# Will this change to a Trainium2 kernel pass its check?

The kernel runs 4 model parts in a row (deberta, vae, musicgen, opt350) on the 8 cores of one Trainium2 chip. It is written with Tile and Bass and kept as a source tree under src/, which a build step joins into one file. The check builds it, runs it in the instruction-level simulator with the race detector on, and compares the outputs with a reference. The source before the change passes.

## The change

~~~diff
--- a/src/schedule.py
+++ b/src/schedule.py
@@ -63,10 +63,11 @@
         embed.keys_of_memory(k, m)
         k.stream.hold(e.norms[1].got[:])
         opt350.load(k, o, "q", "k", "v", "o")
-    def fourth():
-        k.stream.hold(e.got_v[:])
+    def third():
+        opt_attention.turn_keys(k, o)
+        k.stream.hold(e.got_x[:])
         opt350.load(k, o, "up")
-    return first, second, lambda: opt_attention.turn_keys(k, o), fourth
+    return first, second, third
 def last_stores(k, m, e, only):
     vae_attention.store_output(k, e, only)
     musicgen.store_output(k, m)
--- a/src/vae/attention.py
+++ b/src/vae/attention.py
@@ -14,93 +14,87 @@
             if a == KB - 1:
                 s.pe.up(mm)
     return [s.pe.n - KB + 1 + m for m in range(KB)]
-def keep_biased(k, s, out, banks, bias, at):
+def keep(k, s, out, banks, at, scale=None, bias=None):
     steps = []
     for m in range(KB):
-        ps, b = k.arena.bank(banks[m])[:, 0:MINE], k.vp.col(bias, m)
+        ps = k.arena.bank(banks[m])[:, 0:MINE]
+        a, b = (t[:, m:m + 1] if t is not None else None for t in (scale, bias))
         e = s.act if m % 2 == 0 else s.dve
         e.after(s.pe, at[m])
         if m % 2 == 0:
-            e.up(k.nc.scalar.activation(out[:, m, :], ps, ACT.Identity, bias=b))
+            more = {key: value for key, value in (("scale", a), ("bias", b)) if value is not None}
+            e.up(k.nc.scalar.activation(out[:, m, :], ps, ACT.Identity, **more))
+        elif a is None or b is None:
+            e.up(k.nc.vector.tensor_scalar(out[:, m, :], ps, b if a is None else a, None, ALU.add if a is None else ALU.mult))
         else:
-            e.up(k.nc.vector.tensor_scalar(out[:, m, :], ps, b, None, ALU.add))
+            e.up(k.nc.vector.tensor_scalar(out[:, m, :], ps, a, b, ALU.mult, ALU.add))
         steps.append((e, e.n))
     return steps
-def keys(k, v, half):
+def turn_weights(k, v):
+    nc = k.nc
+    with k.sections.open("v_turn_weights") as s:
+        for half, (bank, e) in enumerate(((0, s.act), (1, s.dve))):
+            ps = k.arena.bank_bf(bank).rearrange("p (m c) -> p m c", m=2)
+            for m in range(2):
+                for a in range(KB):
+                    mm = nc.tensor.transpose(ps[:, m, block(a)], v.w["k"][:, a, block(2 * half + m)], k.consts.eye[:])
+            e.after(s.pe, s.pe.up(mm))
+            copy = nc.scalar.copy if half == 0 else nc.vector.tensor_copy
+            e.up(copy(v.w_kT[:, 2 * half:2 * half + 2, :], ps))
+            e.last(v.w_kT, k.arena.psum)
+        s.pe.last(v.w["k"], k.consts.eye, k.arena.psum)
+def query(k, v):
     nc, g, psum = k.nc, v.norms[2], k.arena.psum
-    with k.sections.open(f"v_keys{half}") as s:
+    with k.sections.open("v_query") as s:
+        keep_warm(k, 6, 4)
+        done = groupnorm.combine(k, s, v, 2, k.vp.span("g_at", KB), k.vp.span("b_at", KB))
+        keep_warm(k, 6, 8)
         ready = []
-        if half == 0:
-            keep_warm(k, 6, 4)
-            done = groupnorm.combine(k, s, v, 2, k.vp.span("g_at", KB), k.vp.span("b_at", KB))
-            keep_warm(k, 6, 8)
-            for b in range(KB):
-                a, c = g.a[:, b:b + 1], g.b[:, b:b + 1]
-                e = s.act if b % 2 == 0 else s.dve
-                e.after(s.dve, done)
-                if b % 2 == 0:
-                    e.up(nc.scalar.activation(v.h3[:, b, :], v.x1[:, b, :], ACT.Identity, bias=c, scale=a))
-                else:
-                    e.up(nc.vector.tensor_scalar(v.h3[:, b, :], v.x1[:, b, :], a, c, ALU.mult, ALU.add))
-                ready.append((e, e.n))
-        for a in range(KB):
-            if ready:
-                s.pe.after(*ready[a])
-            for m in (2 * half, 2 * half + 1):
-                mm = nc.tensor.matmul(k.arena.bank(m)[:, 0:MINE], v.w["k"][:, a, block(m)], v.h3[:, a, :], start=a == 0, stop=a == KB - 1)
-                if a == KB - 1:
-                    s.pe.up(mm)
-        for i, e in enumerate((s.act, s.dve)):
-            m = 2 * half + i
-            ps, b = k.arena.bank(m)[:, 0:MINE], k.vp.col("b_k", m)
-            e.after(s.pe, s.pe.n - 1 + i)
-            if i == 0:
-                e.up(nc.scalar.activation(v.kT[half][:, i, :], ps, ACT.Identity, bias=b))
+        for b in range(KB):
+            a, c = g.a[:, b:b + 1], g.b[:, b:b + 1]
+            e = s.act if b % 2 == 0 else s.dve
+            e.after(s.dve, done)
+            if b % 2 == 0:
+                e.up(nc.scalar.activation(v.h3[:, b, :], v.x1[:, b, :], ACT.Identity, bias=c, scale=a))
             else:
-                e.up(nc.vector.tensor_scalar(v.kT[half][:, i, :], ps, b, None, ALU.add))
-        s.pe.last(v.w["k"], v.h3, psum)
-        s.act.last(v.kT[half], k.vp.cols, psum)
-        s.dve.last(v.kT[half], k.vp.cols, psum)
-        if half == 0:
-            s.pe.last(g.sums, k.consts.all32, k.consts.eye)
-            s.act.last(v.x1, v.h3, g.a, g.b)
-            groupnorm.combined(s, g, v.x1, v.h3)
-def values(k, v):
-    nc = k.nc
-    with k.sections.open("v_values") as s:
-        for a in range(KB):
-            mm = nc.tensor.matmul(k.arena.bank(4), v.h3[:, a, :], v.w["v"][:, a, :], start=a == 0, stop=a == KB - 1)
-        s.act.after(s.pe, s.pe.up(mm))
-        s.act.up(nc.scalar.copy(v.v[:, 0:256], k.arena.bank(4)[:, 0:256]))
-        s.act.up(nc.scalar.copy(v.v[:, 256:512], k.arena.bank(4)[:, 256:512]))
-        s.pe.last(v.h3, v.w["v"], k.arena.psum)
-        s.act.last(v.v, k.arena.psum)
-def queries(k, v):
-    with k.sections.open("v_queries") as s:
-        at = spread_out(k, s, v.w["q"], v.h3, None, range(KB))
-        keep_biased(k, s, v.q, range(KB), "b_q", at)
-        s.pe.up(keep_warm(k, 7, 3))
-        s.pe.last(v.h3, v.w["q"], k.consts.eye, k.arena.psum)
-        for e in (s.act, s.dve):
-            e.last(v.q, k.vp.cols, k.arena.psum)
+                e.up(nc.vector.tensor_scalar(v.h3[:, b, :], v.x1[:, b, :], a, c, ALU.mult, ALU.add))
+            ready.append((e, e.n))
+        at = spread_out(k, s, v.w["q"], v.h3, ready, range(KB))
+        ready = keep(k, s, v.q, range(KB), at, bias=k.vp.span("b_q", KB))
+        at = spread_out(k, s, v.w_kT, v.q, ready, (4, 5, 6, 7))
+        keep(k, s, v.qk, (4, 5, 6, 7), at, scale=g.a)
+        s.pe.last(v.w["q"], v.w_kT, v.h3, v.q, g.sums, k.consts.all32, k.consts.eye, psum)
+        s.act.last(v.x1, v.h3, v.q, v.qk, g.b, k.vp.cols, psum)
+        groupnorm.combined(s, g, v.x1, v.h3, v.q, v.qk, k.vp.cols, psum)
+        s.act.last(g.a)
+def turn_x(k, s, v, first, banks):
+    nc, steps = k.nc, []
+    for i, (bank, e) in enumerate(zip(banks, (s.act, s.dve))):
+        ps = k.arena.bank_bf(bank).rearrange("p (r c) -> p r c", r=2)
+        for r in range(2):
+            for c in range(KB):
+                mm = nc.tensor.transpose(ps[:, r, block(c)], v.got_x[:, first + 2 * i + r, c, :], k.consts.eye[:])
+        e.after(s.pe, s.pe.up(mm))
+        copy = nc.scalar.copy if i == 0 else nc.vector.tensor_copy
+        steps.append((e, e.up(copy(v.xr[:, first + 2 * i:first + 2 * i + 2, :], ps))))
+    return steps
 def attend(k, v):
     nc, bank, psum = k.nc, k.arena.bank, k.arena.psum
     with k.sections.open("v_attend") as s:
         pe, act, dve = s.pe, s.act, s.dve
         top, neg, total, inv = (v.top[:, j:j + 1] for j in range(4))
-        for n, c in ((0, 0), (0, 1), (1, 0), (1, 1)):
-            out = bank(5 + n).rearrange("p (r t) -> p r t", t=MINE)
-            nc.tensor.matmul(out, v.q[:, c, :], v.got_k[0][:, 4 * n:4 * n + 4, c, :], start=c == 0, stop=False)
+        turned = turn_x(k, s, v, 0, (0, 1))
         for n, t in ((0, top), (1, inv)):
             out = bank(5 + n).rearrange("p (r t) -> p r t", t=MINE)
-            for c in (2, 3):
-                mm = nc.tensor.matmul(out, v.q[:, c, :], v.got_k[1][:, 4 * n:4 * n + 4, c - 2, :], start=False, stop=c == 3)
+            for c in range(KB):
+                mm = nc.tensor.matmul(out, v.qk[:, c, :], v.got_x[:, 4 * n:4 * n + 4, c, :], start=c == 0, stop=c == KB - 1)
             dve.after(pe, pe.up(mm))
             dve.up(nc.vector.tensor_reduce(t, bank(5 + n), mybir.AxisListType.X, ALU.max))
-        keep_warm(k, 0, 9)
         dve.after(dve)
         act.after(dve, dve.up(nc.vector.tensor_scalar(neg, top, inv, -SCALE, ALU.max, ALU.mult)))
-        dve.after(act, act.up(nc.scalar.activation(v.p[:], bank(5, 2), ACT.Exp, bias=neg, scale=SCALE, accum_out=total)))
+        exp = act.up(nc.scalar.activation(v.p[:], bank(5, 2), ACT.Exp, bias=neg, scale=SCALE, accum_out=total))
+        turned += turn_x(k, s, v, 4, (2, 3))
+        dve.after(act, exp)
         dve.up(nc.vector.reciprocal(inv, total))
         dve.after(dve)
         for half, b in ((0, 4), (1, 7)):
@@ -110,36 +104,41 @@
             for r in range(4):
                 mm = nc.tensor.transpose(ps[:, r, :], cols[:, block(r)], k.consts.eye[:])
             pe.up(mm)
+        at = pe.n
         for half, b, e in ((0, 4, dve), (1, 7, act)):
-            e.after(pe, pe.n - 1 + half)
+            e.after(pe, at - 1 + half)
             ps = k.arena.bank_bf(b)[:, 0:512].rearrange("p (a t) -> p a t", t=MINE)
             copy = nc.vector.tensor_copy if half == 0 else nc.scalar.copy
             e.up(copy(v.pT[:, 4 * half:4 * half + 4, :], ps))
         for r in range(8):
+            pe.after(*turned[r // 2])
             if r % 4 == 0:
                 pe.after(dve if r == 0 else act)
             for m in range(KB):
-                mm = nc.tensor.matmul(bank(m)[:, 0:MINE], v.got_v[:, r, block(m)], v.pT[:, r, :], start=r == 0, stop=r == 7)
+                mm = nc.tensor.matmul(bank(m)[:, 0:MINE], v.xr[:, r, block(m)], v.pT[:, r, :], start=r == 0, stop=r == 7)
                 if r == 7:
                     pe.up(mm)
-        ready = keep_biased(k, s, v.mix, range(KB), "b_v", [pe.n - KB + 1 + m for m in range(KB)])
-        at = spread_out(k, s, v.w["o"], v.mix, ready, range(4, 8))
+        g, last_four = v.norms[2], [pe.n - KB + 1 + m for m in range(KB)]
+        ready = keep(k, s, v.h3, range(KB), last_four, scale=g.a, bias=g.b)
+        at = spread_out(k, s, v.w["v"], v.h3, ready, range(4, 8))
+        ready = keep(k, s, v.mix, range(4, 8), at, bias=k.vp.span("b_v", KB))
+        at = spread_out(k, s, v.w["o"], v.mix, ready, range(KB))
         for m in range(KB):
             dve.after(pe, at[m])
-            out = nc.vector.scalar_tensor_tensor(v.y1T[:, m, :], bank(4 + m)[:, 0:MINE], k.vp.col("b_o", m), v.x1[:, m, :], ALU.add, ALU.add)
+            out = nc.vector.scalar_tensor_tensor(v.y1T[:, m, :], bank(m)[:, 0:MINE], k.vp.col("b_o", m), v.x1[:, m, :], ALU.add, ALU.add)
             pe.after(dve, dve.up(out))
-            mm = nc.tensor.transpose(k.arena.bank_bf(0)[:, block(m)], v.y1T[:, m, :], k.consts.eye[:])
+            mm = nc.tensor.transpose(k.arena.bank_bf(4)[:, block(m)], v.y1T[:, m, :], k.consts.eye[:])
         whole = pe.up(mm)
         for m in range(KB):
-            mm = nc.tensor.transpose(k.arena.bank_bf(1)[0:64, block(m)], v.y1T[:, m, 1:MINE:2], k.consts.eye[:])
+            mm = nc.tensor.transpose(k.arena.bank_bf(5)[0:64, block(m)], v.y1T[:, m, 1:MINE:2], k.consts.eye[:])
         act.after(pe, pe.up(mm))
-        act.up(nc.scalar.copy(v.odd[:], k.arena.bank_bf(1)[0:64, 0:512]))
+        act.up(nc.scalar.copy(v.odd[:], k.arena.bank_bf(5)[0:64, 0:512]))
         act.last(v.odd)
         act.after(pe, whole)
-        act.up(nc.scalar.copy(v.y1[:], k.arena.bank_bf(0)[:, 0:512]))
-        pe.last(v.q, *v.got_k, v.got_v, v.p, v.pT, v.mix, v.w["o"], v.y1T, k.consts.eye, psum)
-        act.last(v.p, v.top, v.pT, v.mix, v.y1, k.vp.cols, psum)
-        dve.last(v.p, v.top, v.pT, v.mix, v.x1, v.y1T, k.vp.cols, psum)
+        act.up(nc.scalar.copy(v.y1[:], k.arena.bank_bf(4)[:, 0:512]))
+        pe.last(v.qk, v.got_x, v.xr, v.p, v.pT, v.h3, v.mix, v.w["v"], v.w["o"], v.y1T, k.consts.eye, psum)
+        act.last(v.p, v.top, v.pT, v.xr, v.h3, v.mix, v.y1, g.a, g.b, k.vp.cols, psum)
+        dve.last(v.p, v.top, v.pT, v.xr, v.h3, v.mix, v.x1, v.y1T, g.a, g.b, k.vp.cols, psum)
 def home(v):
     return v.home[:], lambda rank: v.home[:, rank, :], v.y1[:]
 def store_output(k, v, only):
--- a/src/vae/conv.py
+++ b/src/vae/conv.py
@@ -81,8 +81,11 @@
         s.dve.after(s.pe)
         s.act.after(s.dve, s.dve.up(k.nc.vector.scalar_tensor_tensor(
             pair(v.x1[:, m, :]), pair(ps), k.vp.col("b_c2c", m), x[:, m], ALU.add, ALU.add, accum_out=g.pay[:, m:m + 1])))
+        s.pool.after(s.dve)
         s.act.up(k.nc.scalar.activation(v.junk[:, 0, m, :], v.x1[:, m, :], ACT.Square, accum_out=g.pay[:, KB + m:KB + m + 1]))
+        s.pool.up(k.nc.gpsimd.tensor_copy(v.x1b[:, m, :], v.x1[:, m, :]))
     def finish(s):
+        s.pool.last(v.x1, v.x1b)
         s.act.last(v.y, v.x1, v.junk, g.pay)
         s.dve.last(y0T, v.x1, g.pay)
     convolve(k, v, 1, runs(v.y[:]), keep, finish)
--- a/src/vae/layer.py
+++ b/src/vae/layer.py
@@ -11,7 +11,7 @@
             k.stream.rows(v.w[n], k.ins["vae_w_" + n][:, :])
 def run(k, v, y0T, beside):
     got = [g.got for g in v.norms]
-    with Exchange(k, [got[0][:], got[1][:], got[2][:], v.got_k[0][:], v.got_k[1][:], v.got_v[:], v.rows[:]], 7) as x:
+    with Exchange(k, [got[0][:], got[1][:], got[2][:], v.got_x[:], v.rows[:]], 5) as x:
         conv.prepare(k, v)
         conv.first_stats(k, v, y0T)
         x.gather(0, got[0][:], v.norms[0].pay[:])
@@ -22,15 +22,10 @@
         beside[1]()
         conv.second(k, v, y0T)
         x.gather(2, got[2][:, :, 0:STATS], v.norms[2].pay[:, 0:STATS])
+        x.gather(3, v.got_x[:].rearrange("p r b t -> p r (b t)"), v.x1b[:].rearrange("p b t -> p (b t)"))
+        attention.turn_weights(k, v)
         beside[2]()
-        for half in range(2):
-            attention.keys(k, v, half)
-            mine, all_ = v.kT[half][:].rearrange("p b t -> p (b t)"), v.got_k[half][:].rearrange("p r b t -> p r (b t)")
-            x.gather(3 + 3 * half, all_, mine, hold=half == 1)
-        attention.values(k, v)
-        x.gather(4, v.got_v[:], v.v[:])
-        beside[3]()
-        attention.queries(k, v)
+        attention.query(k, v)
         attention.attend(k, v)
-        x.hand_over(5, v.rows[:], v.odd[:])
+        x.hand_over(4, v.rows[:], v.odd[:])
 
--- a/src/vae/plan.py
+++ b/src/vae/plan.py
@@ -16,9 +16,10 @@
         self.w_c = [at(f"v_w_c{i}", [128, 3, KB, DIM], BF, o + 12_288 * i) for i in range(2)]
         o += 24_576
         self.w = {n: at(f"v_w_{n}", [128, KB, DIM], BF, o + 4_096 * i) for i, n in enumerate("qkvo")}
+        self.w_kT = at("v_w_kT", [128, KB, DIM], BF, VAE_WEIGHTS)
         o = VAE_WORK
-        self.got_k = [at(f"v_got_k{i}", [128, 8, 2, MINE], BF, o + 4_096 * i) for i in range(2)]
-        self.got_v = at("v_got_v", [128, 8, DIM], BF, o + 8_192)
+        self.got_x = at("v_got_x", [128, 8, KB, MINE], BF, o)
+        self.xr = at("v_xr", [128, 8, DIM], BF, o + 8_192)
         o += 16_384
         self.norms = [Norm(at, n, o + 1_088 * n) for n in range(3)]
         o += 3_264
@@ -35,8 +36,8 @@
         self.q = at("v_q", [128, KB, MINE], BF, o)
         self.h3 = at("v_h3", [128, KB, MINE], BF, o + 1_024)
         o += 2_208
-        self.kT = [at(f"v_kT{i}", [128, 2, MINE], BF, o + 512 * i) for i in range(2)]
-        self.v = at("v_v", [128, DIM], BF, o + 1_024)
+        self.x1b = at("v_x1b", [128, KB, MINE], BF, o)
+        self.qk = at("v_qk", [128, KB, MINE], BF, o + 1_024)
         self.junk = at("v_junk", [128, 2, KB, MINE], BF, o + 2_048)
         self.p = at("v_p", [128, 8 * MINE], BF, o + 2_048)
         self.pT = at("v_pT", [128, 8, MINE], BF, o + 4_096)
~~~

## Review

The diff places v_w_kT at VAE_WEIGHTS and puts v_got_x, v_xr, v_x1b and v_qk over the bytes of removed tiles in src/vae/plan.py. Which offsets and sizes do these tiles get, and which other tiles of that file lie on the same bytes?

~~~text
$ cat -n src/vae/plan.py | sed -n '1,60p'
1	from src.common.arena import BF, F32
2	from src.common.map import EDGES, HOME_1, VAE_WEIGHTS, VAE_WORK
3	from src.vae.config import DIM, KB, MINE, PAY, RUN
4	class Norm:
5	    def __init__(self, at, n, o):
6	        self.pay = at(f"v_pay{n}", [128, PAY], F32, o)
7	        self.got = at(f"v_got{n}", [128, 8, PAY], F32, o + 128)
8	        self.sums = at(f"v_sums{n}", [128, 2 * KB], F32, o + 896)
9	        self.mean = at(f"v_mean{n}", [128, 2, KB], F32, o + 928)
10	        self.t = at(f"v_t{n}", [128, 3, KB], F32, o + 960)
11	        self.a = at(f"v_a{n}", [128, KB], F32, o + 1_024)
12	        self.b = at(f"v_b{n}", [128, KB], F32, o + 1_056)
13	class Plan:
14	    def __init__(self, arena):
15	        at, o = arena.place, VAE_WEIGHTS
16	        self.w_c = [at(f"v_w_c{i}", [128, 3, KB, DIM], BF, o + 12_288 * i) for i in range(2)]
17	        o += 24_576
18	        self.w = {n: at(f"v_w_{n}", [128, KB, DIM], BF, o + 4_096 * i) for i, n in enumerate("qkvo")}
19	        o = VAE_WORK
20	        self.got_k = [at(f"v_got_k{i}", [128, 8, 2, MINE], BF, o + 4_096 * i) for i in range(2)]
21	        self.got_v = at("v_got_v", [128, 8, DIM], BF, o + 8_192)
22	        o += 16_384
23	        self.norms = [Norm(at, n, o + 1_088 * n) for n in range(3)]
24	        o += 3_264
25	        self.h = at("v_h", [128, KB, 2, RUN + 2], BF, o)
26	        self.y = at("v_y", [128, KB, MINE], F32, o + 1_056)
27	        self.x1 = at("v_x1", [128, KB, MINE], F32, o + 3_104)
28	        o += 5_152
29	        self.edge = at("v_edge", [128, 4, 32], F32, EDGES)
30	        self.picked = at("v_picked", [128, KB, 4, 32], F32, o)
31	        self.ends = at("v_ends", [128, KB, 4], F32, o + 2_048)
32	        self.valid = at("v_valid", [128, 4], F32, o + 2_112)
33	        self.b_time = at("v_b_time", [128, KB], F32, o + 2_144)
34	        self.top = at("v_top", [128, 4], F32, o + 2_176)
35	        self.q = at("v_q", [128, KB, MINE], BF, o)
36	        self.h3 = at("v_h3", [128, KB, MINE], BF, o + 1_024)
37	        o += 2_208
38	        self.kT = [at(f"v_kT{i}", [128, 2, MINE], BF, o + 512 * i) for i in range(2)]
39	        self.v = at("v_v", [128, DIM], BF, o + 1_024)
40	        self.junk = at("v_junk", [128, 2, KB, MINE], BF, o + 2_048)
41	        self.p = at("v_p", [128, 8 * MINE], BF, o + 2_048)
42	        self.pT = at("v_pT", [128, 8, MINE], BF, o + 4_096)
43	        self.mix = at("v_mix", [128, KB, MINE], BF, o + 6_144)
44	        self.y1T = at("v_y1T", [128, KB, MINE], BF, o + 7_168)
45	        self.y1 = at("v_y1", [128, DIM], BF, o + 2_048)
46	        self.odd = at("v_odd", [64, DIM], BF, o + 3_072)
47	        self.rows = at("v_rows", [128, DIM], BF, o + 8_192)
48	        self.home = at("v_home", [MINE, 8, DIM], BF, HOME_1)
~~~

Plan lines 15-16 put v_w_c0 at VAE_WEIGHTS, so v_w_kT takes its first bytes; v_got_x and v_xr split the 16,384 bytes at VAE_WORK (lines 20-22). Line 15 takes place from src/common/arena.py: how are overlapping tiles ordered there, and what are bank and bank_bf, which the new v_turn_weights section uses?

~~~text
$ cat -n src/common/arena.py | sed -n '1,60p'
1	from concourse import mybir
2	BF, F32 = mybir.dt.bfloat16, mybir.dt.float32
3	SIZE = 212_800
4	BANK = 512
5	class Arena:
6	    def __init__(self, tc, stack):
7	        self.nc = tc.nc
8	        self.base = -(-self.nc.sbuf_base // 64) * 64
9	        slack = self.base - self.nc.sbuf_base
10	        stack.enter_context(self.nc.sbuf_tensor("arena", [128, SIZE + slack], mybir.dt.uint8))
11	        self.psum = stack.enter_context(self.nc.psum_tensor("psum", [128, 8 * BANK], F32))
12	    def place(self, name, shape, dtype, offset):
13	        width = mybir.dt.size(dtype) if hasattr(mybir.dt, "size") else {BF: 2, F32: 4}[dtype]
14	        for n in shape[1:]:
15	            width *= n
16	        assert offset % 32 == 0 and 0 <= offset and offset + width <= SIZE, (name, offset, width)
17	        return self.nc.alloc_sbuf_tensor_at(name, shape, dtype, offset=self.base + offset)
18	    def bank(self, i, n=1):
19	        return self.psum[:, i * BANK:(i + n) * BANK]
20	    def bank_bf(self, i, n=1):
21	        return self.bank(i, n).bitcast(BF)
~~~

Arena lines 12-17 only check bounds and alignment, so shared bytes get no guard there; banks are plain slices of one psum tensor (lines 18-21). The diff orders through sections.open, s.pe, up, after and last, and src/common/arena.py lies beside a section module, likely src/common/section.py: what do up, after and last emit or record?

~~~text
$ cat -n src/common/section.py | sed -n '1,80p'
1	ENGINES = ("tensor", "scalar", "vector", "gpsimd", "sync")
2	class Steps:
3	    def __init__(self, engine, sem, done):
4	        self.engine, self.sem, self.done, self.n = engine, sem, done, 0
5	    def up(self, inst, by=1):
6	        inst.then_inc(self.sem, by)
7	        self.n += by
8	        return self.n
9	    def after(self, other, n=None):
10	        if n != 0:
11	            self.engine.wait_ge(other.sem, other.n if n is None else n)
12	    def last(self, *tensors):
13	        assert self.n, "nothing counted yet"
14	        self.done.setdefault((self.sem, self.n), []).extend(t if hasattr(t, "space") and hasattr(t, "ap") and not hasattr(t, "alloc_name") else t[:] for t in tensors)
15	class Sections:
16	    def __init__(self, tc, nc, sets=2):
17	        self.tc, self.nc, self.turn = tc, nc, 0
18	        self.sets = [{e: tc.alloc_semaphore(f"step_{e}_{i}") for e in ENGINES[:4]} for i in range(sets)]
19	        self.dma = {}
20	    def open(self, name, dma=()):
21	        sems = self.sets[self.turn % len(self.sets)]
22	        self.turn += 1
23	        for d in dma:
24	            if d not in self.dma:
25	                self.dma[d] = self.tc.alloc_semaphore(f"dma_{d}")
26	        return Section(self, name, sems, {d: self.dma[d] for d in dma})
27	class Section:
28	    def __init__(self, owner, name, sems, dma):
29	        self.done = {}
30	        self.guard = owner.tc.tile_critical(name=name, done=self.done)
31	        nc = owner.nc
32	        self.pe, self.act, self.dve, self.pool = (Steps(getattr(nc, e), sems[e], self.done) for e in ENGINES[:4])
33	        self.dma = {d: Steps(nc.sync, sem, self.done) for d, sem in dma.items()}
34	    def __enter__(self):
35	        self.guard.__enter__()
36	        return self
37	    def __exit__(self, *error):
38	        return self.guard.__exit__(*error)
~~~

Section lines 20-32 alternate two semaphore sets and hand the done map of (semaphore, count) to tile_critical; lines 12-14 only record. Lines 9-11 wait with wait_ge. Where does the library define tile_critical, and where does it treat done?

~~~text
$ grep -rnE 'tile_critical|\bdone\b' lib/concourse
(library or docs, not printed)
~~~

The grep pointed to lib/concourse/tile_rust.pyi, lines 849-854, for the definition with its done argument, with related remarks at line 673. Which accesses of a critical body must be listed in done, and when are semaphores cleared?

~~~text
$ cat -n lib/concourse/tile_rust.pyi | sed -n '847,926p'
(library or docs, not printed)
~~~

Lines 849-855 of lib/concourse/tile_rust.pyi showed just the signature, so what done must list is still open, and no code there clears a semaphore. A page under docs may state the rule. Which lines of docs describe tile_critical, its done argument, its body's waits and its semaphores?

~~~text
$ grep -rnE 'done=|tile_critical.*(semaphore|wait|clear|done|order|access)' docs
(library or docs, not printed)
~~~

The grep pointed to docs/trainium-docs/programming-models/02-tile.md lines 118-160, where the rule for done stands; it says already that Tile puts no wait of its own between the instructions of a body and that done values count from entry. For tiles listed in done, what does that page promise?

~~~text
$ cat -n docs/trainium-docs/programming-models/02-tile.md | sed -n '137,168p'
(library or docs, not printed)
~~~

That page says that, with done=, code after a body which depends on what the body did with a tile named in done= waits until that tile's count is reached, and that at such a body's edges it orders tiles which alloc_sbuf_tensor_at put on the same bytes under different names; between the instructions of a body it puts no waits of its own (line 118). Hazard from the diff: in v_attend act copies bank 2 for v_xr (turned[2]), yet the r = 0 products overwrite banks 0-3 after waiting for turned[0] and dve. Which engines do the diff-hidden lines of src/vae/attention.py around the transposes of p make PE and dve wait for?

~~~text
$ cat -n src/vae/attention.py | sed -n '82,144p'
82	        s.pe.up(keep_warm(k, 7, 3))
83	        s.pe.last(v.h3, v.w["q"], k.consts.eye, k.arena.psum)
84	        for e in (s.act, s.dve):
85	            e.last(v.q, k.vp.cols, k.arena.psum)
86	def attend(k, v):
87	    nc, bank, psum = k.nc, k.arena.bank, k.arena.psum
88	    with k.sections.open("v_attend") as s:
89	        pe, act, dve = s.pe, s.act, s.dve
90	        top, neg, total, inv = (v.top[:, j:j + 1] for j in range(4))
91	        for n, c in ((0, 0), (0, 1), (1, 0), (1, 1)):
92	            out = bank(5 + n).rearrange("p (r t) -> p r t", t=MINE)
93	            nc.tensor.matmul(out, v.q[:, c, :], v.got_k[0][:, 4 * n:4 * n + 4, c, :], start=c == 0, stop=False)
94	        for n, t in ((0, top), (1, inv)):
95	            out = bank(5 + n).rearrange("p (r t) -> p r t", t=MINE)
96	            for c in (2, 3):
97	                mm = nc.tensor.matmul(out, v.q[:, c, :], v.got_k[1][:, 4 * n:4 * n + 4, c - 2, :], start=False, stop=c == 3)
98	            dve.after(pe, pe.up(mm))
99	            dve.up(nc.vector.tensor_reduce(t, bank(5 + n), mybir.AxisListType.X, ALU.max))
100	        keep_warm(k, 0, 9)
101	        dve.after(dve)
102	        act.after(dve, dve.up(nc.vector.tensor_scalar(neg, top, inv, -SCALE, ALU.max, ALU.mult)))
103	        dve.after(act, act.up(nc.scalar.activation(v.p[:], bank(5, 2), ACT.Exp, bias=neg, scale=SCALE, accum_out=total)))
104	        dve.up(nc.vector.reciprocal(inv, total))
105	        dve.after(dve)
106	        for half, b in ((0, 4), (1, 7)):
107	            cols = v.p[:, 512 * half:512 * half + 512]
108	            pe.after(dve, dve.up(nc.vector.tensor_scalar(cols, cols, inv, None, ALU.mult)))
109	            ps = k.arena.bank_bf(b)[:, 0:512].rearrange("p (a t) -> p a t", t=MINE)
110	            for r in range(4):
111	                mm = nc.tensor.transpose(ps[:, r, :], cols[:, block(r)], k.consts.eye[:])
112	            pe.up(mm)
113	        for half, b, e in ((0, 4, dve), (1, 7, act)):
114	            e.after(pe, pe.n - 1 + half)
115	            ps = k.arena.bank_bf(b)[:, 0:512].rearrange("p (a t) -> p a t", t=MINE)
116	            copy = nc.vector.tensor_copy if half == 0 else nc.scalar.copy
117	            e.up(copy(v.pT[:, 4 * half:4 * half + 4, :], ps))
118	        for r in range(8):
119	            if r % 4 == 0:
120	                pe.after(dve if r == 0 else act)
121	            for m in range(KB):
122	                mm = nc.tensor.matmul(bank(m)[:, 0:MINE], v.got_v[:, r, block(m)], v.pT[:, r, :], start=r == 0, stop=r == 7)
123	                if r == 7:
124	                    pe.up(mm)
125	        ready = keep_biased(k, s, v.mix, range(KB), "b_v", [pe.n - KB + 1 + m for m in range(KB)])
126	        at = spread_out(k, s, v.w["o"], v.mix, ready, range(4, 8))
127	        for m in range(KB):
128	            dve.after(pe, at[m])
129	            out = nc.vector.scalar_tensor_tensor(v.y1T[:, m, :], bank(4 + m)[:, 0:MINE], k.vp.col("b_o", m), v.x1[:, m, :], ALU.add, ALU.add)
130	            pe.after(dve, dve.up(out))
131	            mm = nc.tensor.transpose(k.arena.bank_bf(0)[:, block(m)], v.y1T[:, m, :], k.consts.eye[:])
132	        whole = pe.up(mm)
133	        for m in range(KB):
134	            mm = nc.tensor.transpose(k.arena.bank_bf(1)[0:64, block(m)], v.y1T[:, m, 1:MINE:2], k.consts.eye[:])
135	        act.after(pe, pe.up(mm))
136	        act.up(nc.scalar.copy(v.odd[:], k.arena.bank_bf(1)[0:64, 0:512]))
137	        act.last(v.odd)
138	        act.after(pe, whole)
139	        act.up(nc.scalar.copy(v.y1[:], k.arena.bank_bf(0)[:, 0:512]))
140	        pe.last(v.q, *v.got_k, v.got_v, v.p, v.pT, v.mix, v.w["o"], v.y1T, k.consts.eye, psum)
141	        act.last(v.p, v.top, v.pT, v.mix, v.y1, k.vp.cols, psum)
142	        dve.last(v.p, v.top, v.pT, v.mix, v.x1, v.y1T, k.vp.cols, psum)
143	def home(v):
144	    return v.home[:], lambda rank: v.home[:, rank, :], v.y1[:]
~~~

Lines 103-117 show dve waiting for no act step but exp, both p scalings on dve, and lines 118-120 PE waiting for dve at r = 0, so bank 2's act copy looks unordered before m = 2. Second hazard, from the schedule hunk: opt350.load runs before v_w_kT and v_w_v are read. Which lines of src place tiles at or around VAE_WEIGHTS, and where do opt350's q and up lie?

~~~text
$ grep -rnE 'VAE_WEIGHTS|VAE_WORK|^[A-Z_0-9, ]+ = .*[0-9]_[0-9]{3}|at\(f?"(o|opt)[a-z0-9]*_(w|up|q)|place|from src.common.map' src
src/opt350/plan.py:2:from src.common.map import OPT_DOWN, OPT_TURNED, OPT_WEIGHTS, OPT_WORK
src/opt350/plan.py:6:        at, o = arena.place, OPT_WEIGHTS
src/opt350/plan.py:7:        self.w = {n: at(f"o_w_{n}", [128, KB, 128], BF, o + 2_048 * i) for i, n in enumerate("qkv")}
src/opt350/plan.py:8:        self.w["o"] = at("o_w_o", [128, DIM], BF, o + 6_144)
src/opt350/plan.py:9:        self.w["up"] = at("o_w_up", [128, KB, HID], BF, o + 8_192)
src/opt350/plan.py:10:        self.w["down"] = at("o_w_down", [128, HB, DIM], BF, OPT_DOWN)
src/opt350/plan.py:16:        self.q = at("o_q", [128, B], F32, o + 384)
src/opt350/plan.py:19:        self.q_two = at("o_q_two", [128, B, 2], F32, o + 672)
src/opt350/plan.py:20:        self.qk = at("o_qk", [128, B, 2], F32, o + 864)
src/opt350/plan.py:21:        self.q_diag = at("o_q_diag", [128, B, 2 * B], BF, o + 1_056)
src/opt350/plan.py:35:        self.work = at("o_work", [128, KB, B], F32, o + 768)
src/deberta/plan.py:2:from src.common.map import DEBERTA_DOWN, DEBERTA_TOKENS, DEBERTA_UP, VAE_WORK
src/deberta/plan.py:6:        at = arena.place
src/deberta/plan.py:54:        self.home = at("d_home", [HALF, 8, 2, KB * 128], BF, VAE_WORK)
src/musicgen/plan.py:2:from src.common.map import MUSICGEN_DOWN, MUSICGEN_WEIGHTS, MUSICGEN_WORK
src/musicgen/plan.py:6:        at, o = arena.place, MUSICGEN_WEIGHTS
src/vae/plan.py:2:from src.common.map import EDGES, HOME_1, VAE_WEIGHTS, VAE_WORK
src/vae/plan.py:15:        at, o = arena.place, VAE_WEIGHTS
src/vae/plan.py:19:        o = VAE_WORK
src/schedule.py:5:from src.common.map import PARAMS
src/common/params.py:17:        self.raw = k.arena.place(f"{layer}_rows", [rows, 128], BF, offset)
src/common/params.py:18:        self.cols = k.arena.place(f"{layer}_cols", [128, rows], F32, offset + 256)
src/common/arena.py:3:SIZE = 212_800
src/common/arena.py:12:    def place(self, name, shape, dtype, offset):
src/common/consts.py:23:        self.eye32 = arena.place("eye32", [128, 128], F32, offset)
src/common/consts.py:24:        self.eye = arena.place("eye", [128, 128], BF, offset + 512)
src/common/consts.py:25:        self.ones = arena.place("ones", [128, 128], BF, offset + 768)
src/common/consts.py:26:        self.eps = arena.place("eps", [128, 1], F32, offset + 1024)
src/common/consts.py:27:        self.all32 = arena.place("tables32", [128, total], F32, offset + 1056)
src/common/consts.py:29:        self.all = arena.place("tables", [128, total], BF, low)
src/common/map.py:1:PARAMS = 5_376
src/common/map.py:2:EDGES = 7_424
src/common/map.py:3:VAE_WEIGHTS = 7_936
src/common/map.py:4:MUSICGEN_WORK = VAE_WEIGHTS
src/common/map.py:5:OPT_WORK = 33_408
src/common/map.py:6:DEBERTA_UP = VAE_WEIGHTS + 40_960
src/common/map.py:8:MUSICGEN_DOWN = OPT_WEIGHTS + 16_384
src/common/map.py:9:DEBERTA_DOWN = DEBERTA_UP + 36_864
src/common/map.py:10:VAE_WORK = DEBERTA_DOWN
src/common/map.py:11:DEBERTA_TOKENS = DEBERTA_DOWN + 36_864
(50 lines in all)
~~~

src/common/map.py lines 3-4 set MUSICGEN_WORK equal to VAE_WEIGHTS = 7,936, so v_w_kT, 4,096 bytes long, also shares bytes with musicgen tiles; the base OPT_WEIGHTS of o_w_up was not in those lines. The schedule hunk calls embed.keys_of_memory(k, m) before this point. Which musicgen tiles does src/musicgen/plan.py put at 7,936 to 12,032?

~~~text
$ cat -n src/musicgen/plan.py | sed -n '1,60p'
1	from src.common.arena import BF, F32
2	from src.common.map import MUSICGEN_DOWN, MUSICGEN_WEIGHTS, MUSICGEN_WORK
3	from src.musicgen.config import DIM, HB, HID, KB, MB, MEM, T, TAIL
4	class Plan:
5	    def __init__(self, arena):
6	        at, o = arena.place, MUSICGEN_WEIGHTS
7	        self.w = {n: at(f"m_w_{n}", [128, KB, 128], BF, o + 2_048 * i) for i, n in enumerate(("q", "k", "v", "cq"))}
8	        o += 8_192
9	        self.w |= {n: at(f"m_w_{n}", [128, MB, 128], BF, o + 1_536 * i) for i, n in enumerate(("ck", "cv"))}
10	        o += 3_072
11	        self.w |= {n: at(f"m_w_{n}", [128, KB, DIM], BF, o + 16_384 * i) for i, n in enumerate(("o", "co"))}
12	        o += 32_768
13	        self.w["up"] = at("m_w_up", [128, KB, HID], BF, o)
14	        self.mem = at("m_mem", [128, MEM], BF, o + 8_192)
15	        self.memT = at("m_memT", [128, MB, T], BF, o + 9_728)
16	        self.ckT = at("m_ckT", [128, T], BF, o + 11_264)
17	        self.cv = at("m_cv", [128, 128], BF, o + 11_520)
18	        self.w["down"] = at("m_w_down", [128, HB, DIM], BF, MUSICGEN_DOWN)
19	        o = MUSICGEN_WORK
20	        self.x = at("m_x", [T, DIM], F32, o)
21	        self.xn = at("m_xn", [T, DIM], BF, o + 4_096)
22	        self.hT = at("m_hT", [128, KB, T], BF, o + 6_144)
23	        o += 8_192
24	        self.qT = at("m_qT", [128, T], BF, o)
25	        self.kT = at("m_kT", [128, T], BF, o + 256)
26	        self.v = at("m_v", [128, 128], BF, o + 512)
27	        self.s = at("m_s", [T, 2, T], F32, o + 768)
28	        self.p = at("m_p", [T, 2, T], BF, o + 1_792)
29	        self.pT = at("m_pT", [T, 2, T], BF, o + 2_304)
30	        self.mix = [at(f"m_mix{i}", [128, T], BF, o + 2_816 + 256 * i) for i in range(2)]
31	        self.got = [at(f"m_got{i}", [128, 8, T], BF, o + 3_328 + 2_048 * i) for i in range(2)]
32	        self.small = at("m_small", [128, 24], F32, o + 7_424)
33	        self.soft = at("m_soft", [128, 4, 2], F32, o + 7_520)
34	        o += 7_552
35	        self.hid = at("m_hid", [128, HB, T], BF, o)
36	        self.part = at("m_part", [T, DIM], BF, o + 1_024)
37	        self.tail = at("m_tail", [128, KB, TAIL], BF, o + 3_072)
38	        self.got_tail = at("m_got_tail", [128, 8, KB * TAIL], BF, o + 3_456)
39	        self.xT_tail = at("m_xT_tail", [128, KB, TAIL], F32, o + 6_528)
40	        o += 7_296
41	        self.got_rows = at("m_got_rows", [128, DIM], BF, o)
42	        self.y2_mine = at("m_y2_mine", [16, DIM], BF, MUSICGEN_WORK + 6_144)
43	        self.y2 = at("m_y2", [128, DIM], BF, MUSICGEN_WORK + 4_096)
~~~

src/musicgen/plan.py lines 19-20 put m_x on 7,936 to 12,032, the very bytes of v_w_kT (4,096 bytes each), while lines 14-17 put mem, memT, ckT and cv 52,224 to 55,808 bytes above MUSICGEN_WEIGHTS. In src/schedule.py, what is traced in the functions beside the vae layer, and do its calls fill m_x or load o_w_up before v_attend?

~~~text
$ cat -n src/schedule.py | sed -n '14,93p'
14	from src.deberta.plan import Plan as DebertaPlan
15	from src.musicgen import embed, mlp
16	from src.musicgen import layer as musicgen
17	from src.musicgen.config import VECTORS as MUSICGEN_VECTORS
18	from src.musicgen.plan import Plan as MusicgenPlan
19	from src.opt350 import attention as opt_attention
20	from src.opt350 import layer as opt350
21	from src.opt350.config import VECTORS as OPT_VECTORS
22	from src.opt350.plan import Plan as OptPlan
23	from src.vae import attention as vae_attention
24	from src.vae import edges
25	from src.vae import layer as vae
26	from src.vae.config import VECTORS as VAE_VECTORS
27	from src.vae.plan import Plan as VaePlan
28	class Kernel:
29	    def __init__(self, tc, ins, outs, stack):
30	        self.tc, self.nc, self.ins, self.outs = tc, tc.nc, ins, outs
31	        self.arena = Arena(tc, stack)
32	        self.consts = Consts(self.nc, self.arena, 0)
33	        self.sections = Sections(tc, self.nc)
34	        self.stream = Stream(tc, self.nc.sync, "stream", 12)
35	        self.start = Stream(tc, self.nc.scalar, "start", 2)
36	        self.side = Stream(tc, self.nc.gpsimd, "side", 4)
37	    def read_index(self):
38	        self.parity_v = self.nc.vector.partition_id() % 2
39	        self.rank_g = self.nc.gpsimd.partition_id()
40	        self.parity_g = self.rank_g % 2
41	def params(k, layer, prefix, names, slot):
42	    vectors = [(n, k.ins[prefix + n] if n != "time" else k.ins[prefix + n][0, :]) for n in names]
43	    return Params(k, layer, vectors, PARAMS + 512 * slot, k.side)
44	def after_norm(k, m, e):
45	    musicgen.load(k, m, "mem", "co", "up")
46	    edges.load(k, e)
47	    k.consts.load_rest(k.side)
48	    k.vp = params(k, "v", "vae_", VAE_VECTORS, 1)
49	    k.mp = params(k, "m", "musicgen_", MUSICGEN_VECTORS, 2)
50	    k.op = params(k, "o", "opt350_", OPT_VECTORS, 3)
51	def between(k, m, o):
52	    musicgen.load(k, m, "down")
53	    opt350.load(k, o, "k_past")
54	    k.consts.cast()
55	    for p in (k.vp, k.mp, k.op):
56	        p.turn(7)
57	def beside_vae(k, d, e, m, o):
58	    def first():
59	        ffn.turn_back(k, d)
60	        k.stream.hold(e.norms[0].got[:])
61	        opt350.load(k, o, "v_past")
62	    def second():
63	        embed.keys_of_memory(k, m)
64	        k.stream.hold(e.norms[1].got[:])
65	        opt350.load(k, o, "q", "k", "v", "o")
66	    def fourth():
67	        k.stream.hold(e.got_v[:])
68	        opt350.load(k, o, "up")
69	    return first, second, lambda: opt_attention.turn_keys(k, o), fourth
70	def last_stores(k, m, e, only):
71	    vae_attention.store_output(k, e, only)
72	    musicgen.store_output(k, m)
73	def run(tc, ins, outs):
74	    with ExitStack() as stack:
75	        stack.enter_context(tc.manual_schedule())
76	        k = Kernel(tc, ins, outs, stack)
77	        nc = k.nc
78	        d, e, m, o = DebertaPlan(k.arena), VaePlan(k.arena), MusicgenPlan(k.arena), OptPlan(k.arena)
79	        k.read_index()
80	        k.consts.load_eye(k.start)
81	        deberta_load.first(k, d)
82	        keep_warm(k, 4, 8, k.consts.ones)
83	        tables.load(k, tables.LN_EXP)
84	        nc.gpsimd.keepalive_nop([nc.gpsimd.lower_ap(d.x[6][:])])
85	        deberta_load.second(k, d)
86	        k.stream.hold(d.win[2][:])
87	        deberta_load.third(k, d)
88	        k.dp = params(k, "d", "deberta_", DEBERTA_VECTORS, 0)
89	        vae.load(k, e, "c1")
90	        deberta.project_and_mix(k, d)
91	        k.stream.hold(d.gotB[64:128])
92	        vae.load(k, e, "c2", *"kvqo")
93	        musicgen.load(k, m, "ck", "cv", "q", "k", "v", "o", "cq")
~~~

Lines 62-69 of src/schedule.py show no direct load of m_x beside the vae layer; whether embed.keys_of_memory writes it, and where OPT_WEIGHTS puts o_w_up, those lines did not show, so both stay open. The bank 2 hazard weighs most: does the detector described in docs flag two accesses that no semaphore orders, or just a clash in simulated time?

~~~text
$ grep -rnE '[Rr]ace detect|race_detect|happens.before|detector' docs
(library or docs, not printed)
~~~

Line 206 of docs/trainium-docs/memories/02-psum.md answers: unordered accesses by two engines to one PSUM bank in one quadrant of partitions are reported, at whatever bytes, so simulated timing gives no excuse. Bank 2 in v_attend has such a pair. m_x under v_w_kT, the bytes of o_w_up and the gather internals stay open. Does the run on the changed kernel report this pair?

## Verdict

1. The change gathers v_x1b into v_got_x and transposes it locally to v_xr through PSUM banks 0-3, in v_attend.
2. Before, lines 118-122 of src/vae/attention.py started the r = 0 products in banks 0-3 with no earlier act or dve copy out of those banks in that body; waiting for dve sufficed.
3. Now turn_x(k, s, v, 4, (2, 3)) makes act read bank 2 (turned[2]) and dve bank 3. Tile does not order a body's instructions among themselves (02-tile.md line 118).
4. At r = 0, PE waits for turned[0] (act, bank 0) and for dve's latest count, which covers banks 1 and 3. It waits for turned[2] first at r = 4, yet m = 2 at r = 0 already overwrites bank 2.
5. No indirect cover: act issues exp, then the bank 2 copy. Of act's steps dve waits for exp alone; both p scalings and the first pT copy (lines 106-117) need no later act step.
6. The detector flags accesses by two engines to one bank and quadrant that nothing orders (02-psum.md line 206).
7. At the edges of a body with done=, Tile orders tiles which alloc_sbuf_tensor_at put on the same bytes under different names (line 154 of 02-tile.md). Open: whether m_x, on v_w_kT's bytes, is live (src/musicgen/plan.py line 20); where o_w_up lies; the renumbered gathers. These weigh less.
8. Outcome: PE's write and act's read of bank 2 race.

Forecast: data race.

## The check

~~~text
tile_stack_deberta_vae_musicgen_opt350.py: 41 modules, 1906 lines
E   concourse.bass_interp.WorkerRaceCondition: Worker process crashed during simulation: 1 (exit code 1), 2 (exit code 1), 3 (exit code 1), 4 (exit code 1), 5 (exit code 1), 6 (exit code 1), 7 (exit code 1), 8 (exit code 1)
E   Worker 1 raised bass_rust.PsumBankConflict: PSUM bank conflict (core 0): PE WRITE(psum) and the earlier Activation READ(psum) both use PSUM bank 2, partitions 0-31, and nothing orders them: the earlier instruction is Activation instruction #120 and engine PE is only synchronized with Activation instructions through #119. Two engines may not access one 2048-byte PSUM bank within the same 32-partition quadrant at the same time, reads included and whether or not their bytes overlap (here partitions 0-127 on Activation and 0-127 on PE): the bank is one single-ported RAM per partition and the hardware does not arbitrate. On trn2 the NEFF runs to completion and NRT reports TRAINIUM_NC_ERROR_TYPE_PSUM_COLLISION (NRT_EXEC_COMPLETED_WITH_ERR, code 1004), a colliding read can return corrupted data and a colliding Activation or DVE write is mostly dropped; measured for every pairing of a PE write, an Activation read or write and a DVE read or write in one block, clean across quadrants and across banks. Order the two with a semaphore wait, or put them on different banks. (neuron-cc's schedul
E   Prior Instruction I-2834 : ACT TensorCopy wait:S[step_tensor_0]>=78 out=[dt.bfloat16@timed_kernel/v_xr_169_set+2048:[[4096, 128], [1, 1024]]] in=[dt.bfloat16@psum_set+2048:[[8192, 128], [1, 1024]]]  update:S[step_scalar_0]++1 layer=timed_kernel
E   Current Instruction I-2868 :  PE Matmult out=[dt.float32@psum_set+1024:[[4096, 128], [1, 128]]] in=[dt.bfloat16@timed_kernel/v_pT_206_set:[[1024, 128], [1, 128]], dt.bfloat16@timed_kernel/v_xr_169_set+256:[[4096, 128], [1, 128]]] start_tensor_calc=True stop_tensor_calc=False tile_size=(128, 128) tile_position=(0, 0)  layer=timed_kernel
E   Prior READ AP: PhysicalAccessPattern(ap=[[8192, 128], [1, 1024]], offset=2048, dtype=dt.bfloat16, dynamic_ap_info=None, memref='psum', memsetref='psum_set', shape_register=None, bass_ap=None)
E   Current WRITE AP: PhysicalAccessPattern(ap=[[4096, 128], [1, 128]], offset=1024, dtype=dt.float32, dynamic_ap_info=None, memref='psum', memsetref='psum_set', shape_register=None, bass_ap=None)
E   Prior Instruction Traceback:
E     File "test_sim_stack_deberta_vae_musicgen_opt350.py", line 1161, in test_tile_stack_deberta_vae_musicgen_opt350
E       _rtest()
E     File "test_sim_stack_deberta_vae_musicgen_opt350.py", line 867, in test_tile_stack_deberta_vae_musicgen_opt350
E       _ret = tile_stack_deberta_vae_musicgen_opt350_kernel(tc, ins, outs)
E     File "src/main.py:8, in tile_stack_deberta_vae_musicgen_opt350_kernel
E       schedule__run(tc, ins, outs)
E     File "src/schedule.py:97, in schedule__run
E       vae_layer__run(k, e, d.y0T, schedule__beside_vae(k, d, e, m, o))
E     File "src/vae/layer.py:29, in vae_layer__run
E       vae_attention__attend(k, v)
E     File "src/vae/attention.py:96, in vae_attention__attend
E       turned += vae_attention__turn_x(k, s, v, 4, (2, 3))
E     File "src/vae/attention.py:79, in vae_attention__turn_x
E       steps.append((e, e.up(copy(v.xr[:, first + 2 * i:first + 2 * i + 2, :], ps))))
E   Current Instruction Traceback:
E     File "test_sim_stack_deberta_vae_musicgen_opt350.py", line 1161, in test_tile_stack_deberta_vae_musicgen_opt350
E       _rtest()
E     File "test_sim_stack_deberta_vae_musicgen_opt350.py", line 867, in test_tile_stack_deberta_vae_musicgen_opt350
E       _ret = tile_stack_deberta_vae_musicgen_opt350_kernel(tc, ins, outs)
E     File "src/main.py:8, in tile_stack_deberta_vae_musicgen_opt350_kernel
E       schedule__run(tc, ins, outs)
E     File "src/schedule.py:97, in schedule__run
E       vae_layer__run(k, e, d.y0T, schedule__beside_vae(k, d, e, m, o))
E     File "src/vae/layer.py:29, in vae_layer__run
E       vae_attention__attend(k, v)
E     File "src/vae/attention.py:118, in vae_attention__attend
E       mm = nc.tensor.matmul(bank(m)[:, 0:vae_config__MINE], v.xr[:, r, vae_attention__block(m)], v.pT[:, r, :], start=r == 0, stop=r == 7)
E   (The other workers' errors are in this exception's `raised`, and on stderr.)
1 failed
~~~

## Finding the cause

The run reported the bank 2 pair: Activation's copy #120 from turn_x at line 96 against PE's product at line 118, with PE synchronized through #119. Do the lines of the changed src/vae/attention.py between 66 and 125 show any other bank reuse in v_attend without a wait, before the wait for turned is moved?

~~~text
$ cat -n src/vae/attention.py | sed -n '66,143p'
66	        s.pe.last(v.w["q"], v.w_kT, v.h3, v.q, g.sums, k.consts.all32, k.consts.eye, psum)
67	        s.act.last(v.x1, v.h3, v.q, v.qk, g.b, k.vp.cols, psum)
68	        groupnorm.combined(s, g, v.x1, v.h3, v.q, v.qk, k.vp.cols, psum)
69	        s.act.last(g.a)
70	def turn_x(k, s, v, first, banks):
71	    nc, steps = k.nc, []
72	    for i, (bank, e) in enumerate(zip(banks, (s.act, s.dve))):
73	        ps = k.arena.bank_bf(bank).rearrange("p (r c) -> p r c", r=2)
74	        for r in range(2):
75	            for c in range(KB):
76	                mm = nc.tensor.transpose(ps[:, r, block(c)], v.got_x[:, first + 2 * i + r, c, :], k.consts.eye[:])
77	        e.after(s.pe, s.pe.up(mm))
78	        copy = nc.scalar.copy if i == 0 else nc.vector.tensor_copy
79	        steps.append((e, e.up(copy(v.xr[:, first + 2 * i:first + 2 * i + 2, :], ps))))
80	    return steps
81	def attend(k, v):
82	    nc, bank, psum = k.nc, k.arena.bank, k.arena.psum
83	    with k.sections.open("v_attend") as s:
84	        pe, act, dve = s.pe, s.act, s.dve
85	        top, neg, total, inv = (v.top[:, j:j + 1] for j in range(4))
86	        turned = turn_x(k, s, v, 0, (0, 1))
87	        for n, t in ((0, top), (1, inv)):
88	            out = bank(5 + n).rearrange("p (r t) -> p r t", t=MINE)
89	            for c in range(KB):
90	                mm = nc.tensor.matmul(out, v.qk[:, c, :], v.got_x[:, 4 * n:4 * n + 4, c, :], start=c == 0, stop=c == KB - 1)
91	            dve.after(pe, pe.up(mm))
92	            dve.up(nc.vector.tensor_reduce(t, bank(5 + n), mybir.AxisListType.X, ALU.max))
93	        dve.after(dve)
94	        act.after(dve, dve.up(nc.vector.tensor_scalar(neg, top, inv, -SCALE, ALU.max, ALU.mult)))
95	        exp = act.up(nc.scalar.activation(v.p[:], bank(5, 2), ACT.Exp, bias=neg, scale=SCALE, accum_out=total))
96	        turned += turn_x(k, s, v, 4, (2, 3))
97	        dve.after(act, exp)
98	        dve.up(nc.vector.reciprocal(inv, total))
99	        dve.after(dve)
100	        for half, b in ((0, 4), (1, 7)):
101	            cols = v.p[:, 512 * half:512 * half + 512]
102	            pe.after(dve, dve.up(nc.vector.tensor_scalar(cols, cols, inv, None, ALU.mult)))
103	            ps = k.arena.bank_bf(b)[:, 0:512].rearrange("p (a t) -> p a t", t=MINE)
104	            for r in range(4):
105	                mm = nc.tensor.transpose(ps[:, r, :], cols[:, block(r)], k.consts.eye[:])
106	            pe.up(mm)
107	        at = pe.n
108	        for half, b, e in ((0, 4, dve), (1, 7, act)):
109	            e.after(pe, at - 1 + half)
110	            ps = k.arena.bank_bf(b)[:, 0:512].rearrange("p (a t) -> p a t", t=MINE)
111	            copy = nc.vector.tensor_copy if half == 0 else nc.scalar.copy
112	            e.up(copy(v.pT[:, 4 * half:4 * half + 4, :], ps))
113	        for r in range(8):
114	            pe.after(*turned[r // 2])
115	            if r % 4 == 0:
116	                pe.after(dve if r == 0 else act)
117	            for m in range(KB):
118	                mm = nc.tensor.matmul(bank(m)[:, 0:MINE], v.xr[:, r, block(m)], v.pT[:, r, :], start=r == 0, stop=r == 7)
119	                if r == 7:
120	                    pe.up(mm)
121	        g, last_four = v.norms[2], [pe.n - KB + 1 + m for m in range(KB)]
122	        ready = keep(k, s, v.h3, range(KB), last_four, scale=g.a, bias=g.b)
123	        at = spread_out(k, s, v.w["v"], v.h3, ready, range(4, 8))
124	        ready = keep(k, s, v.mix, range(4, 8), at, bias=k.vp.span("b_v", KB))
125	        at = spread_out(k, s, v.w["o"], v.mix, ready, range(KB))
126	        for m in range(KB):
127	            dve.after(pe, at[m])
128	            out = nc.vector.scalar_tensor_tensor(v.y1T[:, m, :], bank(m)[:, 0:MINE], k.vp.col("b_o", m), v.x1[:, m, :], ALU.add, ALU.add)
129	            pe.after(dve, dve.up(out))
130	            mm = nc.tensor.transpose(k.arena.bank_bf(4)[:, block(m)], v.y1T[:, m, :], k.consts.eye[:])
131	        whole = pe.up(mm)
132	        for m in range(KB):
133	            mm = nc.tensor.transpose(k.arena.bank_bf(5)[0:64, block(m)], v.y1T[:, m, 1:MINE:2], k.consts.eye[:])
134	        act.after(pe, pe.up(mm))
135	        act.up(nc.scalar.copy(v.odd[:], k.arena.bank_bf(5)[0:64, 0:512]))
136	        act.last(v.odd)
137	        act.after(pe, whole)
138	        act.up(nc.scalar.copy(v.y1[:], k.arena.bank_bf(4)[:, 0:512]))
139	        pe.last(v.qk, v.got_x, v.xr, v.p, v.pT, v.h3, v.mix, v.w["v"], v.w["o"], v.y1T, k.consts.eye, psum)
140	        act.last(v.p, v.top, v.pT, v.xr, v.h3, v.mix, v.y1, g.a, g.b, k.vp.cols, psum)
141	        dve.last(v.p, v.top, v.pT, v.xr, v.h3, v.mix, v.x1, v.y1T, g.a, g.b, k.vp.cols, psum)
142	def home(v):
143	    return v.home[:], lambda rank: v.home[:, rank, :], v.y1[:]
~~~

Lines 66-143 show one unguarded reuse among banks 0-3: bank 2 at line 118, r = 0. Banks 4-7 are rewritten through spread_out after ready steps, whose waits stand above line 66. Banks 0, 1 and 3 are covered by turned[0] and dve's latest count. Does waiting for turned[2] at r = 0 bring the run to a pass?

PE's product at line 118 of src/vae/attention.py writes bank 2 while Activation instruction #120, the copy of bank 2 into v_xr issued from turn_x at line 96, may still read it; PE is synchronized through #119. At r = 0 line 114 waits for turned[0], the act copy of bank 0, and line 116 for dve's latest count. The dve steps at lines 97-111 wait for exp, which act issues before the bank 2 copy, so dve brings no cover. turned[2] is awaited first at r = 4, after m = 2 of r = 0 has overwritten the bank. The change set this off by placing turn_x(k, s, v, 4, (2, 3)) on banks that the products then use.

~~~diff
--- a/src/vae/attention.py
+++ b/src/vae/attention.py
@@ -111,7 +111,7 @@
             copy = nc.vector.tensor_copy if half == 0 else nc.scalar.copy
             e.up(copy(v.pT[:, 4 * half:4 * half + 4, :], ps))
         for r in range(8):
-            pe.after(*turned[r // 2])
+            pe.after(*turned[r // 2 if r else 2])
             if r % 4 == 0:
                 pe.after(dve if r == 0 else act)
             for m in range(KB):
~~~

The bank 2 conflict should go away: at r = 0 PE waits for act's turned[2] count, which follows turned[0] on the same engine, and dve's latest count covers banks 1 and 3. No cycle arises, since that copy waits for earlier PE transposes. The check likely passes.

~~~text
tile_stack_deberta_vae_musicgen_opt350.py: 41 modules, 1906 lines
Relative error of output 0 in the simulator: 2.821e-03
Relative error of output 1 in the simulator: 3.838e-03
Relative error of output 2 in the simulator: 4.667e-03
Relative error of output 3 in the simulator: 9.305e-03
1 passed
~~~

## Why

In v_attend of src/vae/attention.py the change lets act copy bank 2 into v_xr (turn_x, called at line 96), and the r = 0, m = 2 product at line 118 then overwrites that bank. PE had waited for turned[0], an earlier act step, and for dve's latest count; of act's steps dve had waited for exp alone, which precedes the bank 2 copy. The changed kernel's run reported PsumBankConflict on bank 2, with PE synchronized through Activation instruction #119 and the copy being #120. Waiting for turned[2] at r = 0, the one line altered, made the check pass.

In v_attend, the r = 0 products held where PE's waits covered each earlier act or dve copy out of banks 0-3 in that section, or where none existed, and failed where one copy lay beyond them.

Read before the verdict: src/vae/plan.py:1-60, src/common/arena.py:1-60, src/common/section.py:1-80, lib/concourse/tile_rust.pyi:847-926, docs/trainium-docs/programming-models/02-tile.md:137-168, src/vae/attention.py:82-144, src/musicgen/plan.py:1-60, src/schedule.py:14-93.
